# Will this change to a Trainium2 kernel pass its check?

The kernel runs 3 model parts in a row (llama1b, internvit, internlm) on the 8 cores of one Trainium2 chip. It is written with Tile and Bass and kept as a source tree under src/, which a build step joins into one file. The check builds it, runs it in the instruction-level simulator with the race detector on, and compares the outputs with a reference. The source before the change passes.

## The change

~~~diff
--- a/src/common/attention.py
+++ b/src/common/attention.py
@@ -27,7 +27,7 @@
         for a, _ in blocks(keys, P):
             flip(kit, ps[:, a : a + P], item["p"][:, a : a + P])
         item["pT"] = kit.arena.get(self.prefix + ".pT", [P, keys], BF16)
-        (kit.nc.scalar.copy if item["n"] % 5 == 4 else kit.nc.vector.tensor_copy)(item["pT"][:], ps[:])
+        (kit.nc.scalar.copy if item["n"] % 5 in (1, 4) else kit.nc.vector.tensor_copy)(item["pT"][:], ps[:])
     def product(self, item):
         h, n = item["h"], self.keys(item["i"]) // P
         for j in range(n):
@@ -39,7 +39,7 @@
         av = item["av"][:].rearrange("p (h e) -> p h e", h=n)
         kit.nc.vector.tensor_tensor(out=item["mix"][:], in0=av, in1=stat[:, 1, :n].unsqueeze(2).to_broadcast([P, n, 64]), op=ALU.mult)
     def finish(self, item):
-        ps = self.bank(item, 1, [P, self.heads // 2, P], BF16)
+        ps = self.bank(dict(i=item["i"], n=item["i"]), 2, [P, self.heads // 2, P], BF16)
         for a in range(self.heads // 2):
             flip(self.kit, ps[:, a, :], item["mix"][:, 2 * a : 2 * a + 2, :].rearrange("p h e -> p (h e)"))
         self.put(item["i"], ps)
--- a/src/llama1b/load.py
+++ b/src/llama1b/load.py
@@ -1,5 +1,4 @@
 from src.common import norms
-from src.common.arena import Banks
 from src.common.base import BF16, F32, P
 from src.common.flip import flip, put
 from src.llama1b.config import D, EPS, HALF, KD, TILES
@@ -16,19 +15,15 @@
         fetch_tile(k, s, t)
 def fetch_tile(k, s, t):
     k.stream.start(s.x[t], k.ins["llama1b_x"][t * P : (t + 1) * P, :])
-def run(k, s):
-    nc, arena = k.nc, k.arena
-    banks, s.r = Banks(arena, "flip", 0, 5), arena.get("l.r", [P, 2, 8], F32)
-    s.xT = [arena.get(f"l.xT{c}", [P, KD, HALF], BF16) for c in range(2)]
-    for c in range(2):
-        if c == 0:
-            factors(k, s, c)
-        for f in range(KD):
-            ps = banks.get([P, HALF], BF16)
-            for i in range(3):
-                flip(k, ps[:, i * P : (i + 1) * P], s.x[3 * c + i][:].rearrange("t (p k) -> t k p", k=KD)[:, f, :])
-            put(k, s.xT[c][:, f, :], ps[:], s.g_a[:, f : f + 1], engine="scalar" if f % 3 == 2 else "vector")
-            yield
+def start(k, s):
+    s.r, s.xT = k.arena.get("l.r", [P, 2, 8], F32), [k.arena.get(f"l.xT{c}", [P, KD, HALF], BF16) for c in range(2)]
+def run(k, s, c, banks):
+    for f in range(KD):
+        ps = banks.get([P, HALF], BF16)
+        for i in range(3):
+            flip(k, ps[:, i * P : (i + 1) * P], s.x[3 * c + i][:].rearrange("t (p k) -> t k p", k=KD)[:, f, :])
+        put(k, s.xT[c][:, f, :], ps[:], s.g_a[:, f : f + 1], engine="scalar" if f % 3 == 2 else "vector")
+        yield
 def factors(k, s, c):
     for t in range(3 * c, 3 * c + 3):
         norms.squares(k, s.r[:, 0, t : t + 1], s.x[t][:], k.arena.get("l.junk", [P, D], BF16)[:])
--- a/src/llama1b/plan.py
+++ b/src/llama1b/plan.py
@@ -4,9 +4,9 @@
     ("l.w_o", 2 * D * 2, 8, "load", "l.up0"), ("l.w_gate0", 8 * HID, 2, "l.attn0", "l.up1"), ("l.w_up0", 8 * HID, 2, "l.attn0", "l.up1"),
     ("l.w_gate1", 8 * HID, 2, "l.attn1", "l.up1b"), ("l.w_up1", 8 * HID, 2, "l.attn1", "l.up1b"),
     ("l.w_down", 2 * D * 2, 4, "l.down0", "l.down1"),
-    ("l.x", D * 2, 3, "load", "load"), ("l.x1h", D * 2, 3, "load", "l.qkv"), ("l.junk", D * 2, 1, "load", "l.attn0"), ("l.g_raw", 32, 1, "load", "load"), ("l.g_a", 64, 1, "load", "load"), ("l.r", 64, 1, "load", "l.attn0"),
-    ("l.xT0", KD * HALF * 2, 1, "load", "l.qkv"), ("l.xT1", KD * HALF * 2, 1, "load", "l.attn0"), ("l.diag", 512, 2, "load", "l.attn0"),
-    ("l.trig", TILES * 64, 2, "load", "l.qkv"), ("l.trig4", TILES * 256, 2, "load", "l.qkv"), ("l.trigT", T * 2, 2, "load", "l.attn0"), ("l.trigR", HALF * 4, 2, "load", "l.attn0"),
+    ("l.x", D * 2, 3, "load", "load"), ("l.x1h", D * 2, 3, "load", "l.qkv"), ("l.junk", D * 2, 1, "load", "l.attn0"), ("l.g_raw", 32, 1, "load", "load"), ("l.g_a", 64, 1, "load", "l.qkv"), ("l.r", 64, 1, "load", "l.attn0"),
+    ("l.xT0", KD * HALF * 2, 1, "load", "l.qkv"), ("l.xT1", KD * HALF * 2, 1, "load", "l.attn0"), ("l.diag", 512, 3, "load", "l.attn0"),
+    ("l.trig", TILES * 64, 2, "load", "l.qkv"), ("l.trig4", TILES * 256, 2, "load", "l.qkv"), ("l.trigT", T * 2, 2, "load", "l.attn0"), ("l.trigR", HALF * 4, 4, "load", "l.attn0"),
     ("l.qb", HALF * 2, 2, "l.qkv", "l.attn0"), ("l.rot", HALF * 4, 2, "l.qkv", "l.attn0"),
     ("l.q", 2 * HALF * 2, 2, "l.qkv", "l.attn1"), ("l.k", T * 4, 1, "l.qkv", "l.attn1"), ("l.v", TILES * 128, 1, "l.qkv", "l.attn1"),
     ("l.p", T * 2, 4, "l.attn0", "l.attn1"), ("l.pT", T * 2, 3, "l.attn0", "l.attn1"), ("l.stat", 32, 4, "l.attn0", "l.attn1"), ("l.mix", 512, 2, "l.attn0", "l.attn1"),
--- a/src/llama1b/qkv.py
+++ b/src/llama1b/qkv.py
@@ -16,17 +16,17 @@
     heads = [slice(0, 64), slice(64, P)]
     parts = [([(rows, s.k[rows, h, c * HALF : (c + 1) * HALF]) for h, rows in enumerate(heads)], lambda f: s.w_kk[:, f].rearrange("p a e -> p (a e)"), 1.0)]
     parts += [([(slice(0, P), s.q[c][:, a, :])], lambda f, a=a: s.w_q[:, f, a * P : (a + 1) * P], 0.125) for a in range(2)]
-    open_turn, tables = None, None
+    extra, open_turn = prepare(k, s, c), None
     for dst, w, scale in parts:
         ps = acc.get([P, HALF])
         for f in range(KD):
             nc.tensor.matmul(ps[:], lhsT=w(f), rhs=s.xT[c][:, f, :], start=f == 0, stop=f == KD - 1)
+            if f % 3 == 1:
+                next(extra, None)
             if f == 3 and open_turn:
                 open_turn()
-            if f == 8 and not tables:
-                tables = prepare(k, s, c)
             yield
-        open_turn = turn_later(k, s, tables, dst, ps, scale, swaps)
+        open_turn = turn_later(k, s, dst, ps, scale, swaps)
     for i in range(3):
         t, ps = 3 * c + i, acc.get([P, 64])
         for n, _ in enumerate(links(k, ps[:], ((s.xT[c][:, f, i * P : (i + 1) * P], s.w_v[:, f, :]) for f in range(KD)))):
@@ -36,14 +36,18 @@
         nc.scalar.activation(out=s.v[:, t, :], in_=ps[:], func=ACT.Copy, scale=s.r[:, 1, t : t + 1])
 def prepare(k, s, c):
     if c == 0:
-        rope.tables(k, s)
-    else:
-        load.factors(k, s, c)
-    load.roots(k, s, c)
-    return rope.scaled(k, s, c)
-def turn_later(k, s, tables, dst, ps, scale, swaps):
+        yield from rope.prepare(k, s)
+        load.roots(k, s, c)
+        yield
+    yield from rope.scaled(k, s, c)
+    if c == 0:
+        yield from [None] * 4
+        load.factors(k, s, 1)
+        yield
+        load.roots(k, s, 1)
+def turn_later(k, s, dst, ps, scale, swaps):
     def go():
         swapped = swaps.get([P, HALF])
-        rope.turn(k, tables, dst, rope.swap(k, s, ps[:], scale, swapped[:]), swapped[:])
+        rope.turn(k, s.tables, dst, rope.swap(k, s, ps[:], scale, swapped[:]), swapped[:])
     return go
 
--- a/src/llama1b/rope.py
+++ b/src/llama1b/rope.py
@@ -7,32 +7,36 @@
         raw = k.arena.get("l.trig", [P, TILES, 32], BF16)
         k.nc.scalar.dma_start(out=raw[:], in_=k.ins[name].rearrange("(p t) e -> p t e", t=TILES))
         s.trig_raw.append(raw)
-def tables(k, s):
-    nc, arena, s.trig = k.nc, k.arena, []
-    for n, raw in enumerate(s.trig_raw):
-        four = arena.get("l.trig4", [P, TILES, 4, 32], BF16)
-        nc.vector.tensor_copy(four[:], raw[:].unsqueeze(2).to_broadcast([P, TILES, 4, 32]))
-        ps, flat = arena.bank(5 + n, [P, T], BF16, "trig"), arena.get("l.trigT", [P, T], BF16)
-        for t in range(TILES):
-            flip(k, ps[:, t * P : (t + 1) * P], four[:, t].rearrange("p a e -> p (a e)"))
-        nc.vector.tensor_copy(flat[:].rearrange("p (c t) -> p c t", t=TILES), ps[:].rearrange("p (t c) -> p c t", t=TILES))
-        s.trig.append(flat)
+def prepare(k, s):
+    nc, arena, s.trig, fours = k.nc, k.arena, [], []
+    for raw in s.trig_raw:
+        fours.append(arena.get("l.trig4", [P, TILES, 4, 32], BF16))
+        nc.vector.tensor_copy(fours[-1][:], raw[:].unsqueeze(2).to_broadcast([P, TILES, 4, 32]))
     s.perm = arena.get("c.perm", [P, P], BF16)
     ident, view = (x[:].rearrange("p (h s e) -> p h s e", h=2, s=2) for x in (k.consts.ident, s.perm))
     nc.vector.tensor_scalar(out=view[:, :, 0, :], in0=ident[:, :, 1, :], scalar1=-1.0, scalar2=None, op0=ALU.mult)
     nc.vector.tensor_copy(view[:, :, 1, :], ident[:, :, 0, :])
+    yield
+    for n, four in enumerate(fours):
+        ps = arena.bank(5 + n, [P, T], BF16, "trig")
+        for t in range(TILES):
+            flip(k, ps[:, t * P : (t + 1) * P], four[:, t].rearrange("p a e -> p (a e)"))
+        s.trig.append(arena.get("l.trigT", [P, T], BF16))
+        nc.scalar.copy(s.trig[-1][:].rearrange("p (c t) -> p c t", t=TILES), ps[:].rearrange("p (t c) -> p c t", t=TILES))
+    yield
 def scaled(k, s, c):
-    nc, arena, ps = k.nc, k.arena, k.arena.bank(7, [P, HALF], name="spread")
+    nc, arena, ps, diags = k.nc, k.arena, k.arena.bank(7, [P, HALF], name="spread"), []
     for i in range(3):
-        diag = arena.get("l.diag", [P, P], F32)
-        nc.vector.tensor_scalar(out=diag[:], in0=k.consts.identf[:], scalar1=s.r[:, 1, 3 * c + i : 3 * c + i + 1], scalar2=None, op0=ALU.mult)
+        diags.append(arena.get("l.diag", [P, P], F32))
+        nc.vector.tensor_scalar(out=diags[i][:], in0=k.consts.identf[:], scalar1=s.r[:, 1, 3 * c + i : 3 * c + i + 1], scalar2=None, op0=ALU.mult)
+    yield
+    for i, diag in enumerate(diags):
         nc.tensor.matmul(ps[:, i * P : (i + 1) * P], lhsT=k.consts.onesf[:], rhs=diag[:], start=True, stop=True)
-    out = []
+    s.tables = []
     for flat in s.trig:
-        table = arena.get("l.trigR", [P, HALF], F32)
-        nc.vector.tensor_tensor(out=table[:], in0=flat[:, c * HALF : (c + 1) * HALF], in1=ps[:], op=ALU.mult)
-        out.append(table)
-    return out
+        s.tables.append(arena.get("l.trigR", [P, HALF], F32))
+        nc.vector.tensor_tensor(out=s.tables[-1][:], in0=flat[:, c * HALF : (c + 1) * HALF], in1=ps[:], op=ALU.mult)
+    yield
 def swap(k, s, src, scale, ps):
     flat = k.arena.get("l.qb", [P, HALF], BF16)
     k.nc.scalar.mul(flat[:], src, scale)
--- a/src/schedule.py
+++ b/src/schedule.py
@@ -38,10 +38,12 @@
     k.warm.run(7, 16)
     k.consts = consts.Consts(k)
     k.consts.fetch_vectors(k)
-    drain(load.run(k, s))
+    load.start(k, s)
+    load.factors(k, s, 0)
+    drain(load.run(k, s, 0, Banks(k.arena, "flip", 0, 5)))
     enter("l.qkv")
     qkv.start(k, s)
-    drain(qkv.run(k, s, 0, 0))
+    weave(qkv.run(k, s, 0, 0), load.run(k, s, 1, Banks(k.arena, "flip", 3, 2)), 0.25, 24)
     enter("l.attn0")
     weights.up(k, s, 0)
     oproj.residual(k, s)
~~~

## Review

The diff changes the bank call in finish() of src/common/attention.py from 1 with the item's own n to 2 with n equal to i. The question for this look is how bank() turns i and n into a PSUM bank, and in which order finish() runs against the other stages that use banks.

~~~text
$ cat -n src/common/attention.py | sed -n '1,75p'
1	from src.common.base import ACT, ALU, BF16, F32, P, X, blocks
2	from src.common.flip import flip
3	class Attention:
4	    def __init__(self, k, prefix, heads, tiles, q, key, v, put, causal, banks):
5	        self.kit, self.prefix, self.heads, self.tiles, self.q, self.k, self.v, self.put, self.causal, self.banks = k, prefix, heads, tiles, q, key, v, put, causal, banks
6	    def bank(self, item, which, shape, dtype=F32):
7	        of = self.banks(item["i"])[which]
8	        return self.kit.arena.bank(of[item["n"] % len(of)], shape, dtype, ("s", "pT", "av")[which])
9	    def keys(self, i):
10	        return (i + 1) * P if self.causal else self.tiles * P
11	    def score(self, item):
12	        kit, i, h = self.kit, item["i"], item["h"]
13	        nc, mm, c, q, keys = kit.nc, kit.nc.tensor.matmul, kit.consts, self.q(h, i), self.keys(i)
14	        s, full = self.bank(item, 0, [P, -(-keys // 512) * 512]), keys - P if self.causal else keys
15	        for a, n in blocks(full, 512):
16	            mm(s[:, a : a + n], lhsT=q, rhs=self.k(h, a, a + n), start=True, stop=True)
17	        if self.causal:
18	            mm(s[:, full:keys], lhsT=q, rhs=self.k(h, full, keys), start=True, stop=False)
19	            mm(s[:, full:keys], lhsT=c.ident[:], rhs=c.mask[:], start=False, stop=True)
20	        top, total = item["stat"][:, 0, h : h + 1], item["stat"][:, 1, h : h + 1]
21	        nc.vector.tensor_reduce(out=top, in_=s[:, :keys], op=ALU.max, axis=X, negate=True)
22	        item["p"] = kit.arena.get(self.prefix + ".p", [P, keys], BF16)
23	        nc.scalar.activation(out=item["p"][:], in_=s[:, :keys], func=ACT.Exp, bias=top, accum_out=total)
24	    def turn(self, item):
25	        kit, keys = self.kit, self.keys(item["i"])
26	        ps = self.bank(item, 1, [P, keys], BF16)
27	        for a, _ in blocks(keys, P):
28	            flip(kit, ps[:, a : a + P], item["p"][:, a : a + P])
29	        item["pT"] = kit.arena.get(self.prefix + ".pT", [P, keys], BF16)
30	        (kit.nc.scalar.copy if item["n"] % 5 == 4 else kit.nc.vector.tensor_copy)(item["pT"][:], ps[:])
31	    def product(self, item):
32	        h, n = item["h"], self.keys(item["i"]) // P
33	        for j in range(n):
34	            self.kit.nc.tensor.matmul(item["av"][:, h * 64 : h * 64 + 64], lhsT=item["pT"][:, j * P : (j + 1) * P], rhs=self.v(h, j), start=j == 0, stop=j == n - 1)
35	    def divide(self, item):
36	        kit, n, stat = self.kit, self.heads, item["stat"]
37	        kit.nc.vector.reciprocal(stat[:, 1, :n], stat[:, 1, :n])
38	        item["mix"] = kit.arena.get(self.prefix + ".mix", [P, n, 64], BF16)
39	        av = item["av"][:].rearrange("p (h e) -> p h e", h=n)
40	        kit.nc.vector.tensor_tensor(out=item["mix"][:], in0=av, in1=stat[:, 1, :n].unsqueeze(2).to_broadcast([P, n, 64]), op=ALU.mult)
41	    def finish(self, item):
42	        ps = self.bank(item, 1, [P, self.heads // 2, P], BF16)
43	        for a in range(self.heads // 2):
44	            flip(self.kit, ps[:, a, :], item["mix"][:, 2 * a : 2 * a + 2, :].rearrange("p h e -> p (h e)"))
45	        self.put(item["i"], ps)
46	    def run(self, tiles):
47	        todo, items = [(i, h) for i in tiles for h in range(self.heads)], []
48	        last = lambda n: 0 <= n < len(todo) and todo[n][1] == self.heads - 1
49	        for n in range(len(todo) + 5):
50	            if n < len(todo):
51	                i, h = todo[n]
52	                if h == 0:
53	                    shared = dict(stat=self.kit.arena.get(self.prefix + ".stat", [P, 2, 4], F32), av=self.bank(dict(i=i, n=i), 2, [P, self.heads * 64]))
54	                items.append(dict(i=i, h=h, n=n, **shared))
55	                self.score(items[n])
56	            yield
57	            if 2 <= n < len(todo) + 2:
58	                self.turn(items[n - 2])
59	            if 3 <= n < len(todo) + 3:
60	                self.product(items[n - 3])
61	            if last(n - 3):
62	                self.divide(items[n - 3])
63	            if last(n - 4):
64	                self.finish(items[n - 4])
~~~

bank() takes banks(i)[which][n % len], so finish() would now use the av bank chosen by i. run() opens av of tile i+1 at its h == 0, before finish() of tile i, so the length of that list decides. The question is who builds Attention, and where else PSUM banks are opened.

~~~text
$ grep -rnE 'Attention\(|Banks\(|\.bank\(|Attention$|import.*Attention|banks=' src
src/internvit/norm.py:14:    ps = k.arena.bank(bank, [P, KD, 64], BF16, "hT")
src/internvit/attend.py:1:from src.common.attention import Attention
src/internvit/attend.py:28:    return Attention(k, "v", HEADS, TILES, q, lambda h, a, b: s.k[:, h, a:b], lambda h, j: s.v[:, j, half(h)], put, False, banks).run(range(TILES))
src/internvit/oproj.py:10:        ps, cols = k.arena.bank(bank + n, [P, 512], name="o"), slice(n * 512, (n + 1) * 512)
src/schedule.py:74:        drain(ups, down.share(k, s, 0, 0, Banks(k.arena, "y", 0, 4)))
src/schedule.py:82:        down.total(k, s, 0, 0, Banks(k.arena, "total", 6, 2))
src/schedule.py:92:    banks = Banks(k.arena, "y", 0, 4)
src/schedule.py:97:    down.total(k, s, 1, 0, Banks(k.arena, "total", 4, 2))
src/schedule.py:100:    banks = Banks(k.arena, "vqkv", 0, 4)
src/schedule.py:127:        down.total(k, s, half, 1, Banks(k.arena, "total", 0, 2))
src/schedule.py:134:    banks, sums = Banks(k.arena, "up", 0, 4), Banks(k.arena, "sum", 4, 2)
src/internlm/down.py:15:            ps, cols = arena.bank(n, [N, 512], name="y"), slice(n * 512, (n + 1) * 512)
src/internlm/down.py:20:        ps = arena.bank(4, [N, COLS], name="sum")
src/internlm/norm.py:17:    ps = arena.bank(bank, [P, half, 32], BF16, "hT")
src/internlm/up.py:6:    gate, up = (arena.bank(b, [N, HID], name="gu") for b in (0, 2))
src/internlm/up.py:14:    flips = arena.bank(4, [128, KH, 128], BF16, "hidT")
src/common/warm.py:8:        ps = self.k.arena.bank(bank, [P, 512], name="warm")
src/common/arena.py:59:        return self.arena.bank(start, shape, dtype, self.name)
src/common/consts.py:35:        flipped, self.vecs = k.arena.bank(bank, [P, N_ROWS], BF16, "flipped"), k.arena.get("c.vecs", [P, N_ROWS], F32)
src/common/rope.py:10:        ps = arena.bank(4 + len(out), [P, tiles * P], BF16, "trig")
src/common/attention.py:8:        return self.kit.arena.bank(of[item["n"] % len(of)], shape, dtype, ("s", "pT", "av")[which])
src/common/attention.py:14:        s, full = self.bank(item, 0, [P, -(-keys // 512) * 512]), keys - P if self.causal else keys
src/common/attention.py:26:        ps = self.bank(item, 1, [P, keys], BF16)
src/common/attention.py:42:        ps = self.bank(item, 1, [P, self.heads // 2, P], BF16)
src/common/attention.py:53:                    shared = dict(stat=self.kit.arena.get(self.prefix + ".stat", [P, 2, 4], F32), av=self.bank(dict(i=i, n=i), 2, [P, self.heads * 64]))
src/llama1b/rope.py:15:        ps, flat = arena.bank(5 + n, [P, T], BF16, "trig"), arena.get("l.trigT", [P, T], BF16)
src/llama1b/rope.py:25:    nc, arena, ps = k.nc, k.arena, k.arena.bank(7, [P, HALF], name="spread")
src/llama1b/up.py:6:    nc, arena, banks = k.nc, k.arena, Banks(k.arena, "gu", 0, 6)
src/llama1b/attend.py:2:from src.common.attention import Attention
src/llama1b/attend.py:19:    return Attention(k, "l", HEADS, TILES, q, lambda h, a, b: s.k[:, h % 2, a:b], lambda h, j: s.v[:, j, :], put, True, banks).run(range(TILES))
src/llama1b/load.py:21:    banks, s.r = Banks(arena, "flip", 0, 5), arena.get("l.r", [P, 2, 8], F32)
src/llama1b/qkv.py:15:    nc, acc, swaps = k.nc, Banks(k.arena, "qkv", banks, 2), Banks(k.arena, "swap", banks + 2, 1)
src/llama1b/oproj.py:22:    ps, mix = arena.bank(banks, [P, WIDE], name="o"), s.mixO[half]
src/llama1b/oproj.py:35:    both = arena.bank(banks, [P, 2], name="pair")
src/llama1b/oproj.py:48:    flips, hT, hA = arena.bank(bank, [P, 8, P], BF16, "hT"), arena.get("l.hT", [P, KD, owners.OWN], BF16), s.hA[half]
~~~

src/llama1b/attend.py line 19 and src/internvit/attend.py line 28 build Attention; PSUM is also opened in Banks, rope, oproj and others. The question is what the llama banks function returns per tile for the s, pT and av lists, and so which bank finish() now takes and who else shares it.

~~~text
$ cat -n src/llama1b/attend.py | sed -n '1,30p'
1	from src.common import owners
2	from src.common.attention import Attention
3	from src.common.base import BF16, CORES, P
4	from src.llama1b.config import HALF, HEADS, TILES
5	def start(k, s):
6	    nc, arena = k.nc, k.arena
7	    s.mixT = [arena.get("l.mixT", [P, CORES, 2, owners.OWN], BF16) for _ in range(2)]
8	    s.mixO = [arena.get("l.mixO", [P, 2 * HALF + owners.RUN], BF16) for _ in range(2)]
9	    for mix in s.mixO:
10	        nc.gpsimd.memset(mix[:, 2 * HALF :], 0.0)
11	def run(k, s):
12	    nc = k.nc
13	    def put(i, ps):
14	        j = i % 3 * owners.RUN
15	        for a in range(2):
16	            nc.scalar.copy(s.mixT[i // 3][:, :, a, j : j + owners.RUN], ps[:, a, :].rearrange("p (r i) -> p r i", i=owners.RUN))
17	    banks = lambda i: ((0, 2), (1, 3) if i < 4 else (4,), (4,) if i < 3 else (5,))
18	    q = lambda h, i: s.q[i // 3][:, h // 2, i % 3 * P : (i % 3 + 1) * P]
19	    return Attention(k, "l", HEADS, TILES, q, lambda h, a, b: s.k[:, h % 2, a:b], lambda h, j: s.v[:, j, :], put, True, banks).run(range(TILES))
20	def dst(s, half):
21	    return s.mixO[half][:, : 2 * HALF].rearrange("p (r m) -> p r m", r=CORES)
22	def send(x, s, half):
23	    x.scatter((dst(s, half), s.mixT[half][:].rearrange("p s a m -> p s (a m)"), "R p S m -> S p R m"))
~~~

The same grep result points to src/internvit/attend.py line 28, the second user of the shared Attention class. The question is which bank lists that builder passes, above all how many av banks its tiles rotate through when finish() of tile i comes after av of tile i+1 was opened.

~~~text
$ cat -n src/internvit/attend.py | sed -n '1,30p'
1	from src.common.attention import Attention
2	from src.common.base import BF16, CORES, P
3	from src.internvit.config import FIRST, HEADS, OWN, ROW, TILES
4	def pieces(i):
5	    group = 0 if i < 2 else 1
6	    at, end, width, out = i * P, (i + 1) * P, OWN[group], []
7	    while at < end:
8	        r, done = divmod(at - FIRST[group], width)
9	        room = end - at
10	        owners, w = (room // width, width) if done == 0 and room >= width else (1, min(width - done, room))
11	        out.append((at - i * P, w, owners, r, ROW[group] + done))
12	        at += owners * w
13	    return out
14	def start(k, s):
15	    nc, arena = k.nc, k.arena
16	    s.mixT = [arena.get("v.mixT", [P, CORES, 64], BF16) for _ in range(2)]
17	    s.mixA = [arena.get("v.mixA", [P, CORES, 64], BF16) for _ in range(2)]
18	    for mix in s.mixT:
19	        nc.gpsimd.memset(mix[:], 0.0)
20	def run(k, s):
21	    nc, half = k.nc, lambda h: slice(h * 64, h * 64 + 64)
22	    def put(i, ps):
23	        for at, width, owners, r, row in pieces(i):
24	            dst = s.mixT[0 if i < 2 else 1][:, r : r + owners, row : row + width]
25	            nc.scalar.copy(dst, ps[:, 0, at : at + owners * width].rearrange("p (r m) -> p r m", r=owners))
26	    banks = lambda i: ((0, 2), (4,), (5,))
27	    q = lambda h, i: s.q[:, i * P : (i + 1) * P]
28	    return Attention(k, "v", HEADS, TILES, q, lambda h, a, b: s.k[:, h, a:b], lambda h, j: s.v[:, j, half(h)], put, False, banks).run(range(TILES))
29	def send(x, s, group):
30	    x.scatter((s.mixA[group][:], s.mixT[group][:], "R p S m -> S p R m"))
~~~

Both builders give one av bank per tile: llama tiles 0 to 2 use bank 4 and tiles 3 up use 5; internvit uses 5 for all its tiles. run() opens the next tile's av before finish(). The question is whether bank() in src/common/arena.py, lines found by the grep, orders by allocation or by access when a bank is reopened.

~~~text
$ cat -n src/common/arena.py | sed -n '1,60p'
1	from random import Random
2	from src.common.base import F32, size_of
3	LIMIT = 207 * 1024
4	ALIGN = 64
5	BANK = 2048
6	def up(n):
7	    return -(-n // ALIGN) * ALIGN
8	def fit(rows, at):
9	    placed, where, top = [], {}, 0
10	    for name, size, copies, first, last in rows:
11	        total, a, b = up(size) * copies, at[first], at[last]
12	        offset = 0
13	        for lo, hi in sorted((o, o + n) for o, n, c, d in placed if not (d < a or b < c)):
14	            if offset + total <= lo:
15	                break
16	            offset = max(offset, hi)
17	        placed.append((offset, total, a, b))
18	        where[name] = (offset, up(size), copies)
19	        top = max(top, offset + total)
20	    return where, top
21	def pack(rows, order):
22	    at = {stage: i for i, stage in enumerate(order)}
23	    dice = Random(1)
24	    for n in range(2000):
25	        key = lambda r: -up(r[1]) * r[2] * (1 if n == 0 else dice.uniform(0.4, 1) * (1 + n % 3 * (at[r[4]] - at[r[3]])))
26	        where, top = fit(sorted(rows, key=key), at)
27	        if top <= LIMIT:
28	            return where
29	    live = {s: sum(up(r[1]) * r[2] for r in rows if at[r[3]] <= at[s] <= at[r[4]]) for s in order}
30	    raise AssertionError(f"the buffers do not fit; bytes live in each stage: {live}")
31	class Arena:
32	    def __init__(self, tc, stack, rows, order):
33	        self.where, self.order, self.now = pack(rows, order), order, 0
34	        self.life = {name: (order.index(first), order.index(last)) for name, _, _, first, last in rows}
35	        self.sbuf = stack.enter_context(tc.sbuf_pool(name="arena", bufs=1))
36	        self.psum = stack.enter_context(tc.psum_pool(name="banks", bufs=1))
37	        self.turn = {}
38	    def enter(self, stage):
39	        self.now = self.order.index(stage)
40	    def get(self, name, shape, dtype):
41	        first, last = self.life[name]
42	        assert first <= self.now <= last, f"{name} in stage {self.order[self.now]}"
43	        offset, size, copies = self.where[name]
44	        n = self.turn[name] = self.turn.get(name, -1) + 1
45	        free = size_of(dtype)
46	        for d in shape[1:]:
47	            free *= d
48	        assert free <= size, f"{name}: {free} > {size} bytes"
49	        return self.sbuf.tile(list(shape), dtype, offset=offset + n % copies * size, name=name.replace(".", "_"))
50	    def bank(self, first, shape, dtype=F32, name="bank"):
51	        return self.psum.tile(list(shape), dtype, offset=first * BANK, name=name)
52	class Banks:
53	    def __init__(self, arena, name, first, count, width=1):
54	        self.arena, self.name, self.width = arena, name, width
55	        self.starts, self.n = list(range(first, first + count, width)), 0
56	    def get(self, shape, dtype=F32):
57	        start = self.starts[self.n % len(self.starts)]
58	        self.n += 1
59	        return self.arena.bank(start, shape, dtype, self.name)
~~~

bank() opens a PSUM tile at the fixed offset first * 2048 and does no waiting of its own, so Tile decides. At n = 7 product(items[4]) writes av(1) in bank 4, then finish(items[3]) would open another tile there. The question is how Tile orders or refuses tiles that overlap at a given offset.

~~~text
$ grep -rnE '[Oo]verlap.*(tile|slot|release)|(tile|slot|release).*[Oo]verlap|[Dd]eadlock|released.*(tile|access|use)|use.after|after.release' lib/concourse
(library or docs, not printed)
~~~

The result pointed to tile_scheduler.py lines 119 to 146, which raise an exception when parked work remains for good; it did not show how a fixed offset is ordered. The question is which lines of docs/ describe tile release, reuse of a slot, or overlap of tiles at a fixed offset.

~~~text
$ grep -rnE 'offset=|overlap.*tile|tile.*overlap|releas|deadlock|slot wait' docs
(library or docs, not printed)
~~~

docs/trainium-docs/programming-models/02-tile.md line 48 says hand-placed tiles may overlap and that a tile's first write waits for tiles written earlier on those bytes, but the printed line was cut off. The question is how lines 46 to 66 treat a later access to the earlier tile, as in product(items[5]) on av(1) after finish() has written bank 4.

~~~text
$ cat -n docs/trainium-docs/programming-models/02-tile.md | sed -n '44,68p'
(library or docs, not printed)
~~~

Line 48 says the first write waits until tiles written earlier there have had their last use. The flip of finish(0) would then wait for divide() of tile 1, later in program order. Whether that is a cycle depends on whether Tile may reorder. The question is which scheduling mode src/ sets and where attend.run is woven.

~~~text
$ grep -rnE 'manual_schedule|TileContext|priority|add_manual_dep|attend\.run|qkv\.run|def weave|def drain|tile_critical' src
src/schedule.py:44:    drain(qkv.run(k, s, 0, 0))
src/schedule.py:50:    attention = attend.run(k, s)
src/schedule.py:52:        weave(attention, qkv.run(k, s, 1, 5), 8, 0, 12)
src/schedule.py:104:    drain(v_qkv.run(k, v, 0, banks))
src/schedule.py:107:    drain(v_qkv.run(k, v, 1, banks))
src/schedule.py:114:    attention = v_attend.run(k, v)
src/schedule.py:167:        stack.enter_context(tc.manual_schedule(engines=IN_ORDER))
src/common/stream.py:9:        with self.tc.tile_critical(name=f"load{self.n}", done={(sem, 16): [tile]}):
src/common/order.py:1:def drain(*stages):
src/common/order.py:8:def weave(main, side, rate, skip=0, steps=10**6):
~~~

src/schedule.py line 167 enters tc.manual_schedule with engines=IN_ORDER, and line 50 creates the llama attention. The question is which engines IN_ORDER names, since the flips and av matmuls matter only if their engine keeps program order, and which engine flip() uses.

~~~text
$ grep -rnE 'IN_ORDER|^HEADS|HEADS.*=|TILES.*=|def flip|nc\.tensor\.(transpose|matmul)' src
src/internvit/config.py:4:TILES = 5
src/internvit/config.py:6:FIRST, COUNT, GROUP_TILES = (0, 256), (256, 384), (2, 3)
src/internvit/config.py:9:HEADS = 2
src/schedule.py:28:IN_ORDER = {mybir.EngineType.PE, mybir.EngineType.Activation, mybir.EngineType.DVE, mybir.EngineType.Pool, mybir.EngineType.SP}
src/schedule.py:167:        stack.enter_context(tc.manual_schedule(engines=IN_ORDER))
src/internlm/up.py:11:                nc.tensor.matmul(ps[:, cols], lhsT=s.hT[:, f, :], rhs=w[n][f], start=f == 0, stop=f == KD - 1)
src/common/flip.py:2:def flip(k, out_psum, src, row=0):
src/common/flip.py:4:    k.nc.tensor.transpose(out_psum, src, k.consts.ident[block, block])
src/common/flip.py:5:def flip_row(k, ps, src, row=0):
src/common/owners.py:3:HALF_TILES = 3
src/common/warm.py:10:            self.k.nc.tensor.matmul(ps[:], lhsT=self.zeros[:, :P], rhs=self.zeros[:], start=True, stop=True)
src/common/consts.py:36:        k.nc.tensor.transpose(flipped[:], self.rows[:], self.ident[:N_ROWS, :N_ROWS])
src/common/rope.py:26:    nc.tensor.matmul(swap_psum, lhsT=perm[:], rhs=flat[:], start=True, stop=True)
src/common/attention.py:13:        nc, mm, c, q, keys = kit.nc, kit.nc.tensor.matmul, kit.consts, self.q(h, i), self.keys(i)
src/common/attention.py:34:            self.kit.nc.tensor.matmul(item["av"][:, h * 64 : h * 64 + 64], lhsT=item["pT"][:, j * P : (j + 1) * P], rhs=self.v(h, j), start=j == 0, stop=j == n - 1)
src/common/matmul.py:5:        k.nc.tensor.matmul(ps, lhsT=lhsT, rhs=rhs, start=start and n == 0, stop=stop and n == len(pairs) - 1, **where)
src/llama1b/config.py:4:TILES = T // 128
src/llama1b/config.py:6:HEADS = 4
src/llama1b/rope.py:18:        nc.vector.tensor_copy(flat[:].rearrange("p (c t) -> p c t", t=TILES), ps[:].rearrange("p (t c) -> p c t", t=TILES))
src/llama1b/rope.py:29:        nc.tensor.matmul(ps[:, i * P : (i + 1) * P], lhsT=k.consts.onesf[:], rhs=diag[:], start=True, stop=True)
src/llama1b/rope.py:39:    k.nc.tensor.matmul(ps, lhsT=s.perm[:], rhs=flat[:], start=True, stop=True)
src/llama1b/up.py:15:                        nc.tensor.matmul(ps[:], lhsT=w[f][:, m % 4 * P : (m % 4 + 1) * P], rhs=s.hA[half][p][:, :, f % 4, :], start=f == 0, stop=f == 15)
src/llama1b/qkv.py:23:            nc.tensor.matmul(ps[:], lhsT=w(f), rhs=s.xT[c][:, f, :], start=f == 0, stop=f == KD - 1)
src/llama1b/oproj.py:36:    nc.tensor.matmul(both[:], lhsT=k.consts.pair[:], rhs=ss[:, 0:2], start=True, stop=True)
~~~

IN_ORDER at src/schedule.py line 28 holds PE, Activation, DVE, Pool and SP; flip() is a PE transpose and HEADS is 4. In program order PE would wait on a release behind itself. The question is whether lines 36 to 62 run the attention in one pass, and what banks and stages the other changed loads get.

~~~text
$ cat -n src/schedule.py | sed -n '28,72p'
28	IN_ORDER = {mybir.EngineType.PE, mybir.EngineType.Activation, mybir.EngineType.DVE, mybir.EngineType.Pool, mybir.EngineType.SP}
29	def llama_attention(k, s):
30	    enter, s.hA, s.hid, s.x1, s.recv, s.send = k.arena.enter, [], [], [], {}, {}
31	    load.fetch(k, s)
32	    weights.qkv(k, s)
33	    load.fetch_rest(k, s)
34	    s.w_gate, s.w_up = [], []
35	    weights.o(k, s)
36	    rope.fetch(k, s)
37	    k.warm = Warmer(k)
38	    k.warm.run(7, 16)
39	    k.consts = consts.Consts(k)
40	    k.consts.fetch_vectors(k)
41	    drain(load.run(k, s))
42	    enter("l.qkv")
43	    qkv.start(k, s)
44	    drain(qkv.run(k, s, 0, 0))
45	    enter("l.attn0")
46	    weights.up(k, s, 0)
47	    oproj.residual(k, s)
48	    k.consts.vectors(k, 3)
49	    attend.start(k, s)
50	    attention = attend.run(k, s)
51	    with opened(k, [attend.dst(s, 0)]) as x:
52	        weave(attention, qkv.run(k, s, 1, 5), 8, 0, 12)
53	        enter("l.attn1")
54	        weights.up(k, s, 1)
55	        advance(attention, 5)
56	        attend.send(x, s, 0)
57	    with opened(k, oproj.landing(k, s, 0), 4) as x:
58	        weave(attention, oproj.run(k, s, 0, x, 6), 6, 3, 11)
59	    with opened(k, [attend.dst(s, 1)]) as x:
60	        drain(attention)
61	        attend.send(x, s, 1)
62	def llama_mlp(k, s, v, m):
63	    enter = k.arena.enter
64	    enter("l.up0")
65	    ups = up.run(k, s, 0)
66	    with opened(k, oproj.landing(k, s, 1), 4) as x:
67	        advance(ups, 96)
68	        o = oproj.run(k, s, 1, x, 6)
69	        advance(o, 32)
70	        weave(ups, o, 0.1, 0, 60)
71	    enter("l.down0")
72	    weights.down(k, s)
~~~

Line 52 weaves the attention with qkv.run(k, s, 1, 5) in one pass, so swap bank 7 and spread bank 7 meet there, and load.run for half 1 gets banks 3 and 4 at line 44. The question is how weave in src/common/order.py advances its two generators, whether it keeps the attention's own order, and what rate and skip mean.

~~~text
$ cat -n src/common/order.py | sed -n '1,32p'
1	def drain(*stages):
2	    for stage in stages:
3	        for _ in stage:
4	            pass
5	def advance(stage, steps):
6	    for _ in range(steps):
7	        next(stage, None)
8	def weave(main, side, rate, skip=0, steps=10**6):
9	    due = 0.0
10	    for n in range(steps):
11	        if next(main, main) is main:
12	            break
13	        due += rate if n >= skip else 0
14	        while due >= 1:
15	            due -= 1
16	            next(side, None)
17	    drain(side)
~~~

The weave calls next() on one attention generator and drains the side, so the attention keeps its own order. Open hazards: bank 4 of the llama attention, bank 5 of internvit, and the new qkv tiles. The first is decided by lines read. The question is whether the check ends in a cycle of waits.

## Verdict

1. The change moves finish() from the pT bank to the av bank: banks(i)[2], (4,) for llama tiles 0 to 2 (attend.py:17).
2. Before, finish(0) opened a pT tile in bank 1 or 3, apart from av.
3. HEADS is 4. In run() (attention.py:49-64), av(1) is opened at n = 4. Its first matmul, product(items[4]), comes at n = 7, because the index is n - 3. finish(items[3]) follows in the same pass, index n - 4. products of items 5 to 7 and divide of tile 1 come at n = 8 to 10.
4. arena.py:51 places both tiles at 4 * 2048. Tile makes a tile's first write wait for the last use of tiles written earlier on its bytes. The flip of finish(0) therefore waits for divide of tile 1.
5. flip.py:4 is a PE transpose, and schedule.py:28 and 167 keep PE in program order. The products that divide needs stand behind the flip: a cycle. weave (order.py:8-17) does not reorder one generator.
6. internvit has av bank 5 for each tile and HEADS 2, so its finish() likely has the same cycle.
7. Spread and swap share bank 7 at line 52, but spread is used at f = 1 and 4 of the first part and the first swap comes at f = 3 of the second: closed. Half 1 loads use banks 3 and 4, apart from qkv banks 0 to 2, trig 5 and 6, spread 7: closed. SBUF placement and the s.r factors stay open, weighed lower.

Forecast: deadlock.

## The check

~~~text
tile_stack_llama1b_internvit_internlm.py: 40 modules, 1161 lines
E   concourse.bass_interp.DeadlockException: Deadlock detected!
E   Tile l_w_up1_970 (needed by I-4377, InstRemoteWaitInc from src/common/stream.py:9) is waiting for a slot of tag 'offset=65536 bytes=8192 bufs=1 align_bytes=32' of pool 'arena' (bufs=1); live tiles on the bytes of that tag's free slots: l_xT1_248.
E   Tile av_863 (needed by I-864, InstMatmult from src/common/flip.py:4) is waiting for a slot of tag 'offset=8192 bytes=2048 bufs=1 align_bytes=32' of pool 'banks' (bufs=1); all of that tag's slots are held by av_756.
E   If the tiles on a line above must be live at the same time, raise bufs= for their tag or give some of them another tag.
E   If tiles on the same bytes must be live at the same time, give one of them other bytes, for example with offset= or a larger ring window.
Core 0 deadlocked waiting for tile slot l_w_up1_970 (space=SB, bytes=1048576, tag=Some("offset=65536 bytes=8192 bufs=1 align_bytes=32_arena_95")) in I-4377
Core 0 deadlocked waiting for tile slot av_863 (space=PSUM, bytes=262144, tag=Some("offset=8192 bytes=2048 bufs=1 align_bytes=32_banks_98")) in I-864
(cores stuck: [0]; every core's waits and its program are in check.log)
1 failed
~~~

## Finding the cause

The run answered that the check ends in a deadlock: av_863, needed by the transpose at flip.py:4, waits for av_756 at offset 8192, which is bank 4. The line on l_w_up1 and l_xT1 is likely a follower of the stuck PE. The question is whether finish() placed before product() in each pass removes the cycle.

The message names av_863, needed by a transpose from src/common/flip.py:4, waiting at offset 8192 (4 * 2048, bank 4) while av_756 holds it. The changed line in finish() opens its tile in the av bank, and src/llama1b/attend.py:17 gives tiles 0 to 2 the single bank 4. With HEADS = 4, product(items[4]) makes the first write of av(1) at n = 7, then finish(items[3]) of tile 0 writes the same bank in the same pass. The flip must wait for divide() of tile 1 at n = 10, which needs products that stand behind the flip on PE, in program order by src/schedule.py:28 and 167. The lines on l_w_up1 and l_xT1 likely follow from that stopped PE, since half 1 of qkv reads l_xT1 there.

~~~diff
--- a/src/common/attention.py
+++ b/src/common/attention.py
@@ -56,10 +56,10 @@
             yield
             if 2 <= n < len(todo) + 2:
                 self.turn(items[n - 2])
+            if last(n - 4):
+                self.finish(items[n - 4])
             if 3 <= n < len(todo) + 3:
                 self.product(items[n - 3])
             if last(n - 3):
                 self.divide(items[n - 3])
-            if last(n - 4):
-                self.finish(items[n - 4])
 
~~~

The check likely passes. finish(0) then writes bank 4 after divide(0) at n = 6 and before the first write of av(1) at n = 7, so each tile there has its last use before the next first write. The SBUF changes of the qkv part remain the untested risk.

~~~text
tile_stack_llama1b_internvit_internlm.py: 40 modules, 1161 lines
Relative error of output 0 in the simulator: 4.107e-03
Relative error of output 1 in the simulator: 5.170e-03
Relative error of output 2 in the simulator: 6.528e-03
1 passed
~~~

The fix was run again with one part left out at a time (lines of the changed kernel):
- src/common/attention.py:59: needed; without it: E   AssertionError: Releasing unallocated Tile BassTileRelease(name='I-4573', opcode='TileRelease', engine=EngineType.SP, debug=OpDebugInfo(op_name=None, tensorizer_id=None, filename='
- src/common/attention.py:63: needed; without it: E   concourse.bass_interp.DeadlockException: Deadlock detected!

## Why

The changed finish() in src/common/attention.py opened its tile in the av bank, which src/llama1b/attend.py:17 makes bank 4 for tiles 0 to 2. In the pass n = 7, product() first wrote tile 1's av there, and finish() of tile 0 then needed the same bank. Its transpose had to wait for divide() of tile 1, whose remaining products came later in PE's program order. Tile's scheduler stopped the build: av_863, needed by src/common/flip.py:4, waited at offset 8192, held by av_756. With finish() moved before product(), the check passed. The runs do not isolate whether internvit's bank 5 would fail by itself.

In these runs, finish() after product() passed with the pT bank and deadlocked with the av bank, while finish() before product() passed with the av bank.

Read before the verdict: src/common/attention.py:1-75, src/llama1b/attend.py:1-30, src/internvit/attend.py:1-30, src/common/arena.py:1-60, docs/trainium-docs/programming-models/02-tile.md:44-68, src/schedule.py:28-72, src/common/order.py:1-32.
